# Will this change to a Trainium2 kernel pass its check?

The kernel runs 3 model parts in a row (beit, qwen317, starcoder3) on the 8 cores of one Trainium2 chip. It is written with Tile and Bass and kept as a source tree under src/, which a build step joins into one file. The check builds it, runs it in the instruction-level simulator with the race detector on, and compares the outputs with a reference. The source before the change passes.

## The change

~~~diff
--- a/src/qwen/load.py
+++ b/src/qwen/load.py
@@ -14,7 +14,7 @@
     def projection(name, lo, n, credits):
         return k.sb("q_wqkv")[:, :, lo : lo + n], rows(k, f"qwen317_w_{name}"), credits
     def gate_up(c, n, credits):
-        return k.sb("q_wgu")[:, c, n, :, :], rows(k, f"qwen317_w_{('gate', 'up')[n]}")[:, :, c * 256 : (c + 1) * 256], credits
+        return k.sb("q_wgu")[:, c, :, n * 256 : (n + 1) * 256], rows(k, f"qwen317_w_{('gate', 'up')[n]}")[:, :, c * 256 : (c + 1) * 256], credits
     out = [projection("q", 0, 256, None), gate_up(0, 0, None), gate_up(0, 1, None), gate_up(1, 0, mixed), gate_up(1, 1, mixed),
            (k.sb("q_wo")[:], rows(k, "qwen317_w_o"), normed), projection("k", 256, 128, normed), projection("v", 384, 128, normed),
            gate_up(2, 0, handed), gate_up(2, 1, handed)]
--- a/src/qwen/mlp.py
+++ b/src/qwen/mlp.py
@@ -18,8 +18,7 @@
         ordered(k, M, a, j)
         if halfway and j == FT // 2:
             halfway()
-        ps = k.bank(u % 2).rearrange("p (n c) -> p n c", n=2)
-        mm = nc.matmul(ps, k.sb(f"q_hx{a}")[:, j, :], k.sb("q_wgu")[:, c, :, j, :], start=j == 0, stop=j == FT - 1)
+        mm = nc.matmul(k.bank(u % 2), k.sb(f"q_hx{a}")[:, j, :], k.sb("q_wgu")[:, c, j, :], start=j == 0, stop=j == FT - 1)
     mm.then_inc(s["m_u"], 1)
 def up_act(k, u):
     nc, s = k.nc.scalar, k.sem
--- a/src/qwen/plan.py
+++ b/src/qwen/plan.py
@@ -3,7 +3,7 @@
 from src.common.kit import BF, F32
 from src.common.layout import ACTS, TAIL, W1, W2
 def plan():
-    weights, end = stack(W2, ("q_wqkv", (128, 16, 512), BF), ("q_wo", (128, 2, 2048), BF), ("q_wgu", (128, 3, 2, 16, 256), BF), ("q_wdown", (128, 6, 2048), BF))
+    weights, end = stack(W2, ("q_wqkv", (128, 16, 512), BF), ("q_wo", (128, 2, 2048), BF), ("q_wgu", (128, 3, 16, 512), BF), ("q_wdown", (128, 6, 2048), BF))
     assert end == ACTS
     early, end = stack(TAIL, ("q_ss", (16, 2), F32), ("q_ss_all", (128, 2), F32), ("q_cs", (128, 2, 2, 64), BF), ("q_gn", (128, 2, 128), BF))
     attn, end = stack(ACTS + 20_480, ("q_un", (128, 2, 512), F32), ("q_rope", (128, 4, 3, 64), F32), ("q_qk", (128, 2, 3, 128), BF), ("q_qkT", (128, 2, 3, 128), BF))
--- a/src/sections/second.py
+++ b/src/sections/second.py
@@ -18,10 +18,10 @@
     mlp.turn_pe(k, Q, 1)
     mlp.down_pe(k, Q, 0, lambda: mlp.turn_pe(k, Q, 2))
     q_mlp.up_pe(k, 3)
-    q_mlp.up_pe(k, 4, lambda: s_norm.sum_pe(k, 0))
+    q_mlp.up_pe(k, 4)
     mlp.turn_pe(k, Q, 3)
-    s_norm.total_pe(k, 0)
-    q_mlp.up_pe(k, 5)
+    s_norm.sum_pe(k, 0)
+    q_mlp.up_pe(k, 5, lambda: s_norm.total_pe(k, 0))
     mlp.turn_pe(k, Q, 4)
     mlp.down_pe(k, Q, 1, lambda: mlp.turn_pe(k, Q, 5))
     s_mlp.up_pe(k, 0)
@@ -40,8 +40,8 @@
         q_mlp.up_act(k, u)
     mlp.down_act(k, Q, 0)
     q_mlp.up_act(k, 3)
+    q_mlp.up_act(k, 4)
     s_norm.out_act(k, 0)
-    q_mlp.up_act(k, 4)
     s_norm.root_act(k, 0)
     k.warm("Silu", 6)
     q_mlp.up_act(k, 5)
@@ -69,9 +69,9 @@
     mlp.down_dve(k, Q, 0)
     mlp.order_dve(k, Q, 1)
     q_mlp.up_dve(k, 3)
-    s_norm.out_dve(k, 0)
     q_mlp.up_dve(k, 4)
     mlp.turn_dve(k, Q, 3)
+    s_norm.out_dve(k, 0)
     s_norm.moments_dve(k, 0)
     s_norm.norm_dve(k, 0)
     q_mlp.up_dve(k, 5)
~~~

## Review

The diff reorders s_norm and q_mlp calls in src/sections/second.py and changes the layout of q_wgu. This look reads src/sections/second.py, starting from its hunks: what is the order of calls on PE, ACT and DVE around q_mlp.up 3 to 5 and s_norm 0?

~~~text
$ cat -n src/sections/second.py | sed -n '1,80p'
1	from src.beit import tail as b_tail
2	from src.common import exchange, mlp, stream
3	from src.qwen import mlp as q_mlp
4	from src.qwen import oproj as q_oproj
5	from src.star import load as s_load
6	from src.star import mlp as s_mlp
7	from src.star import norm as s_norm
8	Q, S = q_mlp.M, s_mlp.M
9	FIRST_USED = ("q_hx0", "q_hx1", "m_tok", "s_hx0", "s_hx1", "s_bup", "q_recv", "q_y1T", "q_y1", "m_hid", "m_silu", "s_mom", "s_t", "s_h", "s_h_all", "s_wup", "s_wdown", "s_bd", "s_res", "s_part", "s_recv", "s_xa", "s_xb", "s_xr")
10	USED = (*FIRST_USED, "b_y0", "ident", "pick", "ones", "ones32", "twos32", "eps5", "eps6", "warm", "vecs2", "b_y0T", "q_recv_o", "q_h2T", "q_h2_all", "q_wgu", "q_wdown", "q_part", "q_x1T",
11	        "r_sq", "r_g", "r_tok", "r_rs")
12	def pe(k):
13	    q_mlp.up_pe(k, 0, lambda: q_oproj.sum_pe(k, 1))
14	    q_oproj.square_pe(k, 1)
15	    q_mlp.up_pe(k, 1)
16	    mlp.turn_pe(k, Q, 0)
17	    q_mlp.up_pe(k, 2)
18	    mlp.turn_pe(k, Q, 1)
19	    mlp.down_pe(k, Q, 0, lambda: mlp.turn_pe(k, Q, 2))
20	    q_mlp.up_pe(k, 3)
21	    q_mlp.up_pe(k, 4, lambda: s_norm.sum_pe(k, 0))
22	    mlp.turn_pe(k, Q, 3)
23	    s_norm.total_pe(k, 0)
24	    q_mlp.up_pe(k, 5)
25	    mlp.turn_pe(k, Q, 4)
26	    mlp.down_pe(k, Q, 1, lambda: mlp.turn_pe(k, Q, 5))
27	    s_mlp.up_pe(k, 0)
28	    s_mlp.up_pe(k, 1)
29	    s_norm.rows_pe(k, 0)
30	    mlp.turn_pe(k, S, 0)
31	    s_mlp.up_pe(k, 2, lambda: s_norm.sum_pe(k, 1))
32	    mlp.turn_pe(k, S, 1)
33	    s_norm.total_pe(k, 1)
34	    mlp.down_pe(k, S, 0, lambda: mlp.turn_pe(k, S, 2))
35	    s_norm.rows_pe(k, 1)
36	def act(k):
37	    q_oproj.rows_act(k, 1)
38	    k.warm("Silu", 3)
39	    for u in (0, 1, 2):
40	        q_mlp.up_act(k, u)
41	    mlp.down_act(k, Q, 0)
42	    q_mlp.up_act(k, 3)
43	    s_norm.out_act(k, 0)
44	    q_mlp.up_act(k, 4)
45	    s_norm.root_act(k, 0)
46	    k.warm("Silu", 6)
47	    q_mlp.up_act(k, 5)
48	    mlp.down_act(k, Q, 1)
49	    s_norm.rows_act(k, 0)
50	    k.warm("Gelu_apprx_tanh", 4)
51	    for u in (0, 1):
52	        s_mlp.up_act(k, u)
53	    s_norm.out_act(k, 1)
54	    s_mlp.up_act(k, 2)
55	    s_norm.root_act(k, 1)
56	    k.warm("Gelu_apprx_tanh", 5)
57	    mlp.down_act(k, S, 0)
58	    s_norm.rows_act(k, 1)
59	def dve(k):
60	    mlp.order_dve(k, Q, 0)
61	    q_oproj.rows_dve(k, 1)
62	    q_oproj.norm_dve(k, 1)
63	    q_mlp.up_dve(k, 0)
64	    q_mlp.up_dve(k, 1)
65	    mlp.turn_dve(k, Q, 0)
66	    q_mlp.up_dve(k, 2)
67	    mlp.turn_dve(k, Q, 1)
68	    mlp.turn_dve(k, Q, 2)
69	    mlp.down_dve(k, Q, 0)
70	    mlp.order_dve(k, Q, 1)
71	    q_mlp.up_dve(k, 3)
72	    s_norm.out_dve(k, 0)
73	    q_mlp.up_dve(k, 4)
74	    mlp.turn_dve(k, Q, 3)
75	    s_norm.moments_dve(k, 0)
76	    s_norm.norm_dve(k, 0)
77	    q_mlp.up_dve(k, 5)
78	    mlp.turn_dve(k, Q, 4)
79	    mlp.turn_dve(k, Q, 5)
80	    mlp.down_dve(k, Q, 1)
~~~

The printed lines give the order: PE runs s_norm.sum_pe(0) inside up_pe(4) and total_pe(0) before up_pe(5); ACT and DVE place out_act/out_dve before up 4. The next look reads src/qwen/mlp.py, named in the diff: which banks, semaphores and counts do up_pe, up_act and up_dve use, and where is the halfway hook placed?

~~~text
$ cat -n src/qwen/mlp.py | sed -n '1,60p'
1	from src.common import stream
2	from src.common.kit import ACT, MUL
3	from src.common.mlp import CHUNK, CHUNKS, ordered
4	from src.qwen import load
5	from src.qwen.config import FT
6	class M:
7	    arrived, gathered, input, tiles, order = "h2_in", "q_h2_all", "q_hx", FT, 0
8	    down, down_load, part, recv = "q_wdown", load.WDOWN, "q_part", "q_recv"
9	    unit, half, first, chunks, sent = 0, 0, 0, 4, 32
10	def up_pe(k, u, halfway=None):
11	    nc, s, a, c = k.nc.tensor, k.sem, u // CHUNKS, u % CHUNKS
12	    if a == 0:
13	        stream.landed(k, nc, load.GATE_UP[2 * c])
14	        stream.landed(k, nc, load.GATE_UP[2 * c + 1])
15	    if u >= 2:
16	        nc.wait_ge(s["m_h"], u - 1)
17	    for j in range(FT):
18	        ordered(k, M, a, j)
19	        if halfway and j == FT // 2:
20	            halfway()
21	        ps = k.bank(u % 2).rearrange("p (n c) -> p n c", n=2)
22	        mm = nc.matmul(ps, k.sb(f"q_hx{a}")[:, j, :], k.sb("q_wgu")[:, c, :, j, :], start=j == 0, stop=j == FT - 1)
23	    mm.then_inc(s["m_u"], 1)
24	def up_act(k, u):
25	    nc, s = k.nc.scalar, k.sem
26	    nc.wait_ge(s["m_u"], u + 1)
27	    if u >= 2:
28	        nc.wait_ge(s["m_h"], u - 1)
29	    nc.activation(k.sb("m_silu")[:, u % 2, :], k.bank(u % 2)[:, 0:CHUNK], ACT.Silu).then_inc(s["m_s"], 1)
30	def up_dve(k, u):
31	    nc, s = k.nc.vector, k.sem
32	    nc.wait_ge(s["m_s"], u + 1)
33	    if u >= 2:
34	        nc.wait_ge(s["m_t"], u - 1)
35	    nc.tensor_tensor(k.sb("m_tok")[:, u % 2, :], k.bank(u % 2)[:, CHUNK : 2 * CHUNK], k.sb("m_silu")[:, u % 2, :], MUL).then_inc(s["m_h"], 1)
~~~

src/qwen/mlp.py shows banks 0 and 1 by u % 2, gate in columns 0 to CHUNK and up above it, with the hook at j == FT // 2 before that matmul. The diff moves s_norm functions, so src/star/norm.py, imported at line 7 of second.py, follows: which banks, tiles and semaphores do sum_pe, total_pe, out_act, out_dve, root_act and moments_dve use?

~~~text
$ cat -n src/star/norm.py | sed -n '1,75p'
1	from src.common import exchange, rows
2	from src.common.consts import column
3	from src.common.counts import ROOT_STAR, STAT_STAR
4	from src.common.kit import ACT, ADD, FREE, MAX, MUL, SUB
5	from src.star.config import D, FT, WRAP
6	SEMS = ("f_p", "f_d", "f_sq", "f_x", "f_rows")
7	REMOTE = ("h3_in0", "h3_in1", "y1_in")
8	ROWS, RES = 256, 384
9	def sum_pe(k, a):
10	    nc, s = k.nc.tensor, k.sem
11	    nc.wait_ge(s[f"p_in{a}"], exchange.LANDED)
12	    nc.wait_ge(*((s["f_rows"], 2) if a else (s["root"], ROOT_STAR)))
13	    rows.add_up(k, k.bank(3), k.sb("q_recv")[:, a, :], WRAP).then_inc(s["f_p"], 1)
14	def out_dve(k, a):
15	    nc, s, y1 = k.nc.vector, k.sem, k.sb("q_y1T")[:, a, 0:256]
16	    nc.wait_ge(s["f_p"], 3 * a + 1)
17	    nc.tensor_tensor(y1, k.bank(3)[:, 0:256], k.sb("q_x1T")[:, a, :], ADD).then_inc(s["f_d"], 1)
18	    nc.wait_ge(s["f_d"], 9 * a + 1)
19	    tok = k.sb("r_tok")[:, a, :].rearrange("p (h s q) -> p s h q", h=2, q=16)
20	    halves = y1.rearrange("p (h n q) -> p h q n", h=2, q=16)
21	    nc.tensor_reduce(tok[:, 0, :, :], halves, axis=FREE, op=ADD)
22	    nc.wait_ge(s["f_sq"], a + 1)
23	    nc.tensor_reduce(tok[:, 1, :, :], k.sb("r_sq")[:, a, :].rearrange("p (h n q) -> p h q n", h=2, q=16), axis=FREE, op=ADD).then_inc(s["stat"], 1)
24	def out_act(k, a):
25	    nc, s = k.nc.scalar, k.sem
26	    nc.wait_ge(s["f_d"], 9 * a + 1)
27	    nc.activation(k.sb("r_sq")[:, a, :], k.sb("q_y1T")[:, a, 0:256], ACT.Square).then_inc(s["f_sq"], 1)
28	def order_dve(k, a):
29	    nc, s, y1 = k.nc.vector, k.sem, k.sb("q_y1T")[:, a, :]
30	    nc.tensor_copy(y1[:, 256:384], y1[:, 0:128]).then_inc(s["f_x"], 1)
31	    if a:
32	        nc.wait_ge(s["f_rows"], 2)
33	    nc.tensor_copy(k.sb("s_xa")[:].rearrange("p (t j q) -> p t j q", t=2, q=16), y1[:, 0:256].rearrange("p (j t q) -> p t j q", t=2, q=16))
34	    nc.wait_ge(s["f_x"], 2 * a + 1)
35	    nc.tensor_copy(k.sb("s_xb")[:].rearrange("p (t j q) -> p t j q", t=3, q=16), y1.rearrange("p (j t q) -> p t j q", t=3, q=16)).then_inc(s["f_x"], 1)
36	def rows_pe(k, a):
37	    nc, s, ps = k.nc.tensor, k.sem, k.bank_bf(3)
38	    nc.wait_ge(s["f_x"], 2 * a + 2)
39	    for n in range(5):
40	        src = k.sb("s_xa")[:, n * 128 : (n + 1) * 128] if n < 2 else k.sb("s_xb")[:, (n - 2) * 128 : (n - 1) * 128]
41	        t = nc.transpose(ps[:, n * 128 : (n + 1) * 128], src, k.sb("ident")[:])
42	    t.then_inc(s["f_p"], 1)
43	def total_pe(k, a):
44	    nc, s, tok = k.nc.tensor, k.sem, k.sb("r_tok")[:, a, :]
45	    nc.wait_ge(s["stat"], STAT_STAR + a + 1)
46	    nc.matmul(k.bank(3)[:, 256:288], k.sb("twos32")[:].to_broadcast([128, 128]), tok[:, 0:32], start=True, stop=False)
47	    nc.matmul(k.bank(3)[:, 256:288], k.sb("ones32")[:].to_broadcast([128, 128]), tok[:, 32:64], start=False, stop=True).then_inc(s["f_p"], 1)
48	def rows_act(k, a):
49	    nc, s = k.nc.scalar, k.sem
50	    nc.wait_ge(s["f_p"], 3 * a + 3)
51	    nc.activation(k.sb("q_y1")[:, a, :], k.bank_bf(3)[:, 0:ROWS], ACT.Copy).then_inc(s["f_rows"], 1)
52	    nc.activation(k.sb("s_xr")[:, a, :], k.bank_bf(3)[:, ROWS : ROWS + RES], ACT.Copy).then_inc(s["f_rows"], 1)
53	def rows_pool(k, a):
54	    k.nc.gpsimd.wait_ge(k.sem["f_rows"], 2 * a + 1)
55	    def place(rank):
56	        return k.y1_all[a * 128 + 16 * rank : a * 128 + 16 * rank + 16, :].rearrange("q (j c) -> j q c", j=8)
57	    exchange.to_first(k, [(place, k.sb("q_y1")[:, a, :])], "y1_in")
58	def moments_dve(k, a):
59	    nc, s, ps = k.nc.vector, k.sem, k.bank(3)
60	    mean, sq, var = (k.sb("s_mom")[:, a, n * 16 : (n + 1) * 16] for n in range(3))
61	    nc.wait_ge(s["f_p"], 3 * a + 2)
62	    nc.tensor_scalar(mean, ps[:, 256:272], 1.0 / D, 0.0, MUL, ADD).then_inc(s["f_d"], 1)
63	    nc.wait_ge(s["f_d"], 9 * a + 2)
64	    nc.tensor_tensor(sq, mean, mean, MUL).then_inc(s["f_d"], 1)
65	    nc.wait_ge(s["f_d"], 9 * a + 3)
66	    nc.scalar_tensor_tensor(var, ps[:, 272:288], 1.0 / D, sq, MUL, SUB).then_inc(s["f_d"], 1)
67	    nc.wait_ge(s["f_d"], 9 * a + 4)
68	    nc.tensor_scalar(var, var, 0.0, 0.0, MAX, ADD).then_inc(s["f_d"], 1)
69	def root_act(k, a):
70	    nc, s = k.nc.scalar, k.sem
71	    nc.wait_ge(s["f_d"], 9 * a + 5)
72	    nc.activation(k.sb("r_rs")[:, a, :], k.sb("s_mom")[:, a, 32:48], ACT.Sqrt, bias=k.sb("eps5")[:]).then_inc(s["root"], 1)
73	def norm_dve(k, a):
74	    nc, s, rs, y1 = k.nc.vector, k.sem, k.sb("r_rs")[:, a, :], k.sb("q_y1T")[:, a, 0:256]
75	    t, g, h = k.sb("s_t")[:, a, :], k.sb("r_g")[:, a, :], k.sb("s_h")[:, a, :]
~~~

src/star/norm.py shows bank 3 in use by sum_pe, out_dve, total_pe and moments_dve, with waits on p_in0, root, stat, f_p, f_d and f_sq. The moved calls now follow mlp.turn_pe(Q, 3), from src/common/mlp.py as imported in second.py: which banks, tiles and waits do turn_pe, turn_dve, down_pe and ordered use?

~~~text
$ cat -n src/common/mlp.py | sed -n '1,80p'
1	from src.common import exchange, stream
2	from src.common.kit import ACT, BF
3	CHUNKS, CHUNK = 3, 256
4	SEMS = ("m_o", "m_u", "m_s", "m_h", "m_t", "m_e", "m_d", "m_ed", "m_ea", "p_sent")
5	REMOTE = ("p_in0", "p_in1", "p_in2", "p_in3", "p_last")
6	ROWS = [("m_hid", (128, 2, 6, 128), BF), ("m_silu", (128, 2, CHUNK), BF)]
7	FIRST_BANK = 2
8	def order_dve(k, M, a):
9	    nc, s = k.nc.vector, k.sem
10	    nc.wait_ge(s[f"{M.arrived}{a}"], exchange.LANDED)
11	    if M.half and a:
12	        nc.wait_ge(s["p_sent"], M.sent)
13	    for g in range(M.tiles // 4):
14	        out = k.sb(f"{M.input}{a}")[:, 4 * g : 4 * g + 4, :].rearrange("p j (r q) -> p r j q", q=16)
15	        src = k.sb(M.gathered)[:, a, :, 64 * g : 64 * g + 64].rearrange("p r (j q) -> p r j q", q=16)
16	        nc.tensor_copy(out, src).then_inc(s["m_o"], 1)
17	def ordered(k, M, a, j):
18	    if j % 4 == 0:
19	        k.nc.tensor.wait_ge(k.sem["m_o"], M.order + M.tiles // 4 * a + j // 4 + 1)
20	def turn_pe(k, M, u):
21	    nc, s, n, a = k.nc.tensor, k.sem, M.unit + u, u // CHUNKS
22	    nc.wait_ge(s["m_h"], n + 1)
23	    nc.wait_ge(s["m_e"], n)
24	    if u % CHUNKS == 0:
25	        nc.wait_ge(s["m_ed"], (M.first + M.chunks * a) // 2)
26	    for m in range(2):
27	        t = nc.transpose(k.bank_bf(4)[:, m * 128 : (m + 1) * 128], k.sb("m_tok")[:, n % 2, m * 128 : (m + 1) * 128], k.sb("ident")[:])
28	    t.then_inc(s["m_t"], 1)
29	def turn_dve(k, M, u):
30	    nc, s, n, a, c = k.nc.vector, k.sem, M.unit + u, u // CHUNKS, u % CHUNKS
31	    nc.wait_ge(s["m_t"], n + 1)
32	    if c == 0 and M.half:
33	        nc.wait_ge(s["m_d"], M.before * (a + 1))
34	    nc.tensor_copy(k.sb("m_hid")[:, a, 2 * c : 2 * c + 2, :], k.bank_bf(4)[:, 0:CHUNK].rearrange("p (m t) -> p m t", m=2)).then_inc(s["m_e"], 1)
35	def down_pe(k, M, a, last_turn):
36	    nc, s = k.nc.tensor, k.sem
37	    for c in range(M.chunks):
38	        n = M.first + M.chunks * a + c
39	        if c >= 4:
40	            nc.wait_ge(s["m_ea" if c % 2 else "m_ed"], (n - 4) // 2 + 1)
41	        elif c == 0 and n:
42	            nc.wait_ge(s["m_ed"], n // 2)
43	            nc.wait_ge(s["m_ea"], n // 2)
44	        for m in range(6):
45	            if c == 0 and a == 0:
46	                stream.landed(k, nc, M.down_load + m)
47	            if c == 0 and m == 0:
48	                nc.wait_ge(s["m_e"], M.unit + CHUNKS * a + 2)
49	            if c == 0 and m == 4:
50	                last_turn()
51	                nc.wait_ge(s["m_e"], M.unit + CHUNKS * (a + 1))
52	            bank = FIRST_BANK if c == 0 else 4 + c % 4
53	            mm = nc.matmul(k.bank(bank), k.sb("m_hid")[:, a, m, :], k.sb(M.down)[:, m, c * 512 : (c + 1) * 512], start=m == 0, stop=m == 5)
54	        mm.then_inc(s["m_d"], 1)
55	def down_dve(k, M, a):
56	    empty(k, k.nc.vector, M, a, 0)
57	def down_act(k, M, a):
58	    empty(k, k.nc.scalar, M, a, 1)
59	def empty(k, engine, M, a, odd):
60	    s = k.sem
61	    if M.sent:
62	        engine.wait_ge(s["p_sent"], M.sent)
63	    for c in range(odd, M.chunks, 2):
64	        engine.wait_ge(s["m_d"], M.first + M.chunks * a + c + 1)
65	        out, ps = k.sb(M.part)[:, a, c * 512 : (c + 1) * 512], k.bank(4 + c % 4 if c else FIRST_BANK)
66	        if odd:
67	            engine.activation(out, ps, ACT.Copy).then_inc(s["m_ea"], 1)
68	        else:
69	            engine.tensor_copy(out, ps).then_inc(s["m_ed"], 1)
70	def down_pool_in_two(k, M, a):
71	    nc, s, n, half = k.nc.gpsimd, k.sem, M.first + M.chunks * a, M.chunks // 2
72	    for lo, hi, landed in ((0, half, f"p_in{M.half + a}"), (half, M.chunks, "p_last")):
73	        nc.wait_ge(s["m_ed"], n // 2 + (hi + 1) // 2)
74	        nc.wait_ge(s["m_ea"], n // 2 + hi // 2)
75	        at = slice(lo * 512, hi * 512)
76	        exchange.scatter(k, k.sb(M.recv)[:, a, at], k.sb(M.part)[:, a, at], "R (S q) c -> S (R q) c", landed, "p_sent")
77	def down_pool(k, M, a):
78	    nc, s, n = k.nc.gpsimd, k.sem, M.first + M.chunks * (a + 1)
79	    nc.wait_ge(s["m_ed"], n // 2)
80	    nc.wait_ge(s["m_ea"], n // 2)
~~~

src/common/mlp.py puts turn_pe in bank 4 and down_pe in bank 2 or 4 to 7, so bank 3 stays apart from them. The diff changes q_wgu in load.py, mlp.py and plan.py: where else in src are q_wgu, GATE_UP, mixed, handed, ROOT_STAR, STAT_STAR or bank 3 named?

~~~text
$ grep -rnE 'q_wgu|GATE_UP|W2\b|ROOT_STAR|STAT_STAR|bank(_bf)?\(3\)|def (bank|bank_bf|warm|landed)|"stat"\]|"root"\]|mixed|handed' src
src/qwen/mlp.py:13:        stream.landed(k, nc, load.GATE_UP[2 * c])
src/qwen/mlp.py:14:        stream.landed(k, nc, load.GATE_UP[2 * c + 1])
src/qwen/mlp.py:22:        mm = nc.matmul(ps, k.sb(f"q_hx{a}")[:, j, :], k.sb("q_wgu")[:, c, :, j, :], start=j == 0, stop=j == FT - 1)
src/qwen/attn.py:19:        ps = k.bank(3)[:, g * 256 : g * 256 + 128 * (a + 1)]
src/qwen/attn.py:56:    nc.tensor_reduce(mx, k.bank(3)[:, 0:512].rearrange("p (g r) -> p g r", g=2)[:, :, 0 : 128 * (a + 1)], axis=FREE, op=MAX, negate=True).then_inc(s["q_sd"], 1)
src/qwen/attn.py:65:        nc.activation(k.sb("q_p")[:, a, g, 0 : 128 * (a + 1)], k.bank(3)[:, g * 256 : g * 256 + 128 * (a + 1)], ACT.Exp, bias=small[:, MX + n : MX + n + 1],
src/qwen/plan.py:4:from src.common.layout import ACTS, TAIL, W1, W2
src/qwen/plan.py:6:    weights, end = stack(W2, ("q_wqkv", (128, 16, 512), BF), ("q_wo", (128, 2, 2048), BF), ("q_wgu", (128, 3, 2, 16, 256), BF), ("q_wdown", (128, 6, 2048), BF))
src/qwen/plan.py:17:    assert end == W2
src/qwen/plan.py:18:    recv2, _ = stack(W2, ("q_recv", (128, 2, 2048), BF))
src/qwen/load.py:10:GATE_UP = (WGU, WGU + 1, WGU + 2, WGU + 3, WGU2, WGU2 + 1)
src/qwen/load.py:13:    mixed, normed, handed, joined = (("a_in", 80),), (("h_in1", 16),), (("y_in1", 16), ("ss_in1", 16)), (("h2_in0", 16),)
src/qwen/load.py:17:        return k.sb("q_wgu")[:, c, n, :, :], rows(k, f"qwen317_w_{('gate', 'up')[n]}")[:, :, c * 256 : (c + 1) * 256], credits
src/qwen/load.py:18:    out = [projection("q", 0, 256, None), gate_up(0, 0, None), gate_up(0, 1, None), gate_up(1, 0, mixed), gate_up(1, 1, mixed),
src/qwen/load.py:20:           gate_up(2, 0, handed), gate_up(2, 1, handed)]
src/qwen/load.py:22:    out += [(k.sb("q_wdown")[:, m, :], down[:, m, :], handed if m < 3 else joined) for m in range(6)]
src/qwen/qkv.py:32:    nc.activation(small[:, RS + a : RS + a + 1], k.sb("q_ss_all")[:, a : a + 1], ACT.Sqrt, bias=k.sb("eps6")[:], scale=1.0 / 1024).then_inc(s["root"], 1)
src/qwen/qkv.py:35:    nc.wait_ge(s["root"], ROOT_QIN + a + 1)
src/qwen/qkv.py:48:    nc.activation(small[:, FR + 4 * a : FR + 4 * a + 3], small[:, SSU + 3 * a : SSU + 3 * a + 3], ACT.Sqrt, bias=k.sb("eps6")[:], scale=1.0 / DH).then_inc(s["root"], 1)
src/qwen/qkv.py:66:    nc.wait_ge(s["root"], ROOT_QK + a + 1)
src/qwen/oproj.py:42:        nc.wait_ge(s["root"], ROOT_QMLP + 1)
src/qwen/oproj.py:43:    rows.add_up(k, k.bank(3), k.sb("q_recv_o")[:, a, :], FT).then_inc(s["x_p"], 1)
src/qwen/oproj.py:46:    nc.wait_ge(s["stat"], STAT_QMLP + a + 1)
src/qwen/oproj.py:47:    nc.matmul(k.bank(3)[:, 256:272], k.sb("ones32")[:].to_broadcast([128, 128]), k.sb("r_tok")[:, a, 0:16], start=True, stop=True).then_inc(s["x_p"], 1)
src/qwen/oproj.py:52:    nc.tensor_tensor(x1.rearrange("p (n c) -> p n c", n=2), k.bank(3)[:, 0:256].rearrange("p (n c) -> p n c", n=2), y0, ADD).then_inc(s["x_d"], 1)
src/qwen/oproj.py:57:    nc.tensor_reduce(k.sb("r_tok")[:, a, 0:16], rows.by_token(k.sb("r_sq")[:, a, :]), axis=FREE, op=ADD).then_inc(s["stat"], 1)
src/qwen/oproj.py:63:    nc.activation(k.sb("r_rs")[:, a, :], k.bank(3)[:, 256:272], ACT.Sqrt, bias=k.sb("eps6")[:], scale=1.0 / D).then_inc(s["root"], 1)
src/qwen/oproj.py:66:    nc.wait_ge(s["root"], ROOT_QMLP + a + 1)
src/sections/second.py:10:USED = (*FIRST_USED, "b_y0", "ident", "pick", "ones", "ones32", "twos32", "eps5", "eps6", "warm", "vecs2", "b_y0T", "q_recv_o", "q_h2T", "q_h2_all", "q_wgu", "q_wdown", "q_part", "q_x1T",
src/common/kit.py:17:    def bank(self, b, n=1):
src/common/kit.py:19:    def bank_bf(self, b, n=1):
src/common/kit.py:21:    def warm(self, name, n):
src/common/stream.py:14:def landed(k, engine, n):
src/common/counts.py:2:ROOT_LN1, ROOT_LN2, ROOT_QIN, ROOT_QK, ROOT_QMLP, ROOT_STAR = 0, 5, 6, 8, 10, 12
src/common/counts.py:3:STAT_LN1, STAT_LN2, STAT_QMLP, STAT_STAR = 0, 5, 6, 8
src/common/layout.py:3:W2 = W1 + 43_520
src/common/layout.py:4:ACTS = W2 + 98_304
src/beit/tail.py:20:def bank(k, a):
src/beit/attn.py:42:def banks(k, u):
src/beit/fold.py:30:            mm = nc.matmul(k.bank(3)[:, n : n + 1], w[:, n, j, :], b[:, j : j + 1], start=j == 0, stop=j == FT - 1)
(75 lines in all)
~~~

The grep names q_wgu reads in src/qwen/mlp.py line 22 and writes in src/qwen/load.py line 17, with plan.py line 6 placing it after W2, though only 40 of 75 lines printed. src/qwen/plan.py, in the diff, follows: which addresses does it give q_wgu, q_y1T and m_hid?

~~~text
$ cat -n src/qwen/plan.py | sed -n '1,60p'
1	from src.common import mlp
2	from src.common.arena import stack
3	from src.common.kit import BF, F32
4	from src.common.layout import ACTS, TAIL, W1, W2
5	def plan():
6	    weights, end = stack(W2, ("q_wqkv", (128, 16, 512), BF), ("q_wo", (128, 2, 2048), BF), ("q_wgu", (128, 3, 2, 16, 256), BF), ("q_wdown", (128, 6, 2048), BF))
7	    assert end == ACTS
8	    early, end = stack(TAIL, ("q_ss", (16, 2), F32), ("q_ss_all", (128, 2), F32), ("q_cs", (128, 2, 2, 64), BF), ("q_gn", (128, 2, 128), BF))
9	    attn, end = stack(ACTS + 20_480, ("q_un", (128, 2, 512), F32), ("q_rope", (128, 4, 3, 64), F32), ("q_qk", (128, 2, 3, 128), BF), ("q_qkT", (128, 2, 3, 128), BF))
10	    assert end == ACTS + 30_720
11	    attn2, end = stack(ACTS + 34_816, ("q_junk", (128, 3, 128), BF), ("q_v", (128, 2, 128), BF), ("q_p", (128, 2, 2, 256), BF), ("q_pT", (128, 2, 4, 128), BF),
12	                       ("q_small", (128, 64), F32))
13	    assert end <= ACTS + 40_960
14	    attn3, end = stack(ACTS + 45_568, ("b_hg", (128, 2, 256), BF), ("q_mixT", (128, 2, 2, 128), BF))
15	    attn4, end = stack(ACTS + 49_152, ("q_tab", (128, 2, 4, 3, 64), F32))
16	    recv, end = stack(W1 + 35_328, ("q_recv_o", (128, 2, 2048), BF))
17	    assert end == W2
18	    recv2, _ = stack(W2, ("q_recv", (128, 2, 2048), BF))
19	    wide, _ = stack(ACTS, ("q_h_all", (128, 2, 8, 256), BF), ("q_h2_all", (128, 2, 8, 256), BF))
20	    turned = stack(ACTS + 8_192, ("q_hT0", (128, 16, 128), BF))[0] + stack(ACTS + 30_720, ("q_hT1", (128, 16, 128), BF))[0]
21	    inputs, _ = stack(ACTS + 28_672, ("q_hx0", (128, 16, 128), BF), ("q_hx1", (128, 16, 128), BF))
22	    tok, _ = stack(TAIL + 64, ("m_tok", (128, 2, 256), BF))
23	    part, _ = stack(ACTS, ("q_part", (128, 2, 2048), BF))
24	    acts, end = stack(ACTS + 40_960, ("q_x1T", (128, 2, 256), F32), ("q_h2T", (128, 2, 256), BF), ("q_y1T", (128, 2, 384), BF), ("q_y1", (128, 2, 256), BF),
25	                      *mlp.ROWS, ("r_sq", (128, 2, 256), F32), ("r_g", (128, 2, 384), F32), ("r_tok", (128, 2, 64), F32), ("r_rs", (128, 2, 16), F32),
26	                      ("s_mom", (128, 2, 48), F32), ("s_h", (128, 2, 384), BF))
27	    assert end <= ACTS + 58_880, end - ACTS
28	    return weights + early + attn + attn2 + attn3 + attn4 + recv + recv2 + wide + turned + inputs + tok + part + acts
~~~

The same grep puts the q_wgu loads and their credits in src/qwen/load.py lines 13 to 22, and the first hunk of the diff changes its line 17. This look asks which credits each q_wgu load carries.

~~~text
$ cat -n src/qwen/load.py | sed -n '1,40p'
1	from src.beit.load import END as BEIT_END, rows
2	from src.common.kit import MUL
3	WQ = BEIT_END
4	WGU = WQ + 1
5	WO = WGU + 4
6	WKV = WO + 1
7	WGU2 = WKV + 2
8	WDOWN = WGU2 + 2
9	END = WDOWN + 6
10	GATE_UP = (WGU, WGU + 1, WGU + 2, WGU + 3, WGU2, WGU2 + 1)
11	SEMS = ("q_small_in",)
12	def loads(k):
13	    mixed, normed, handed, joined = (("a_in", 80),), (("h_in1", 16),), (("y_in1", 16), ("ss_in1", 16)), (("h2_in0", 16),)
14	    def projection(name, lo, n, credits):
15	        return k.sb("q_wqkv")[:, :, lo : lo + n], rows(k, f"qwen317_w_{name}"), credits
16	    def gate_up(c, n, credits):
17	        return k.sb("q_wgu")[:, c, n, :, :], rows(k, f"qwen317_w_{('gate', 'up')[n]}")[:, :, c * 256 : (c + 1) * 256], credits
18	    out = [projection("q", 0, 256, None), gate_up(0, 0, None), gate_up(0, 1, None), gate_up(1, 0, mixed), gate_up(1, 1, mixed),
19	           (k.sb("q_wo")[:], rows(k, "qwen317_w_o"), normed), projection("k", 256, 128, normed), projection("v", 384, 128, normed),
20	           gate_up(2, 0, handed), gate_up(2, 1, handed)]
21	    down = rows(k, "qwen317_w_down")
22	    out += [(k.sb("q_wdown")[:, m, :], down[:, m, :], handed if m < 3 else joined) for m in range(6)]
23	    assert len(out) == END - WQ
24	    return out
25	def small_sp(k):
26	    s = k.sem["q_small_in"]
27	    for n, name in enumerate(("cos", "sin")):
28	        k.nc.sync.dma_start(out=k.sb("q_cs")[:, :, n, :], in_=k.ins[f"qwen317_{name}"][:, :].rearrange("(a p) c -> p a c", p=128)).then_inc(s, 16)
29	    for n, name in enumerate(("qn", "kn")):
30	        k.nc.sync.dma_start(out=k.sb("q_gn")[:, n, :], in_=k.ins[f"qwen317_g_{name}"][:].partition_broadcast(128)).then_inc(s, 16)
31	def tables_pool(k):
32	    nc, cs, gn, tab = k.nc.gpsimd, k.sb("q_cs"), k.sb("q_gn"), k.sb("q_tab")
33	    nc.wait_ge(k.sem["o_d"], 13)
34	    nc.wait_ge(k.sem["q_small_in"], 64)
35	    for t in range(4):
36	        half = slice(0, 64) if t in (0, 3) else slice(64, 128)
37	        for n, heads in enumerate((slice(0, 2), slice(2, 3))):
38	            shape = [128, 2, 2 - n, 64]
39	            c = cs[:, :, t % 2, :].unsqueeze(2).to_broadcast(shape)
40	            g = gn[:, n, half].unsqueeze(1).unsqueeze(1).to_broadcast(shape)
~~~

plan.py gives q_wgu chunks of 16,384 bytes in either layout and puts m_hid and q_y1T in disjoint ranges; load.py gives both halves of each chunk equal credits. plan.py places tiles with stack, so which other stack calls, including those of the sections before and after, place tiles in the bytes of q_wgu?

~~~text
$ grep -rnE 'stack\(|^(W1|ACTS|TAIL|[A-Z0-9_]+ = (W|A|T)[A-Z0-9]*)' src
src/qwen/plan.py:6:    weights, end = stack(W2, ("q_wqkv", (128, 16, 512), BF), ("q_wo", (128, 2, 2048), BF), ("q_wgu", (128, 3, 2, 16, 256), BF), ("q_wdown", (128, 6, 2048), BF))
src/qwen/plan.py:8:    early, end = stack(TAIL, ("q_ss", (16, 2), F32), ("q_ss_all", (128, 2), F32), ("q_cs", (128, 2, 2, 64), BF), ("q_gn", (128, 2, 128), BF))
src/qwen/plan.py:9:    attn, end = stack(ACTS + 20_480, ("q_un", (128, 2, 512), F32), ("q_rope", (128, 4, 3, 64), F32), ("q_qk", (128, 2, 3, 128), BF), ("q_qkT", (128, 2, 3, 128), BF))
src/qwen/plan.py:11:    attn2, end = stack(ACTS + 34_816, ("q_junk", (128, 3, 128), BF), ("q_v", (128, 2, 128), BF), ("q_p", (128, 2, 2, 256), BF), ("q_pT", (128, 2, 4, 128), BF),
src/qwen/plan.py:14:    attn3, end = stack(ACTS + 45_568, ("b_hg", (128, 2, 256), BF), ("q_mixT", (128, 2, 2, 128), BF))
src/qwen/plan.py:15:    attn4, end = stack(ACTS + 49_152, ("q_tab", (128, 2, 4, 3, 64), F32))
src/qwen/plan.py:16:    recv, end = stack(W1 + 35_328, ("q_recv_o", (128, 2, 2048), BF))
src/qwen/plan.py:18:    recv2, _ = stack(W2, ("q_recv", (128, 2, 2048), BF))
src/qwen/plan.py:19:    wide, _ = stack(ACTS, ("q_h_all", (128, 2, 8, 256), BF), ("q_h2_all", (128, 2, 8, 256), BF))
src/qwen/plan.py:20:    turned = stack(ACTS + 8_192, ("q_hT0", (128, 16, 128), BF))[0] + stack(ACTS + 30_720, ("q_hT1", (128, 16, 128), BF))[0]
src/qwen/plan.py:21:    inputs, _ = stack(ACTS + 28_672, ("q_hx0", (128, 16, 128), BF), ("q_hx1", (128, 16, 128), BF))
src/qwen/plan.py:22:    tok, _ = stack(TAIL + 64, ("m_tok", (128, 2, 256), BF))
src/qwen/plan.py:23:    part, _ = stack(ACTS, ("q_part", (128, 2, 2048), BF))
src/qwen/plan.py:24:    acts, end = stack(ACTS + 40_960, ("q_x1T", (128, 2, 256), F32), ("q_h2T", (128, 2, 256), BF), ("q_y1T", (128, 2, 384), BF), ("q_y1", (128, 2, 256), BF),
src/qwen/load.py:4:WGU = WQ + 1
src/qwen/load.py:5:WO = WGU + 4
src/qwen/load.py:6:WKV = WO + 1
src/qwen/load.py:7:WGU2 = WKV + 2
src/qwen/load.py:8:WDOWN = WGU2 + 2
src/qwen/load.py:9:END = WDOWN + 6
src/main.py:43:        rows, end = arena.stack(CONSTS, *consts.rows())
src/common/arena.py:17:def stack(offset, *rows):
src/common/layout.py:2:W1 = 3_328
src/common/layout.py:3:W2 = W1 + 43_520
src/common/layout.py:4:ACTS = W2 + 98_304
src/common/layout.py:5:TAIL = ACTS + 66_176
src/beit/plan.py:5:    weights, _ = stack(W1, ("b_toep", (128, 2, 1152), BF), ("b_wqkv", (128, 3, 8, 128), BF), ("b_wo", (128, 8, 1024), BF),
src/beit/plan.py:7:    folded, _ = stack(W1 + 35_328, ("b_wf", (128, 3, 8, 128), BF), ("b_bvb", (128, 128), F32), ("b_vrow", (1, 128), F32), ("b_one", (1, 128), F32),
src/beit/plan.py:9:    weights2, _ = stack(ACTS + 40_960, ("b_p", (128, 3, 640), BF))
src/beit/plan.py:10:    packs, _ = stack(ACTS + 55_296, ("vec_rows0", (128, 128), BF), ("vec_rows1", (128, 128), BF), ("vec_rows2", (128, 128), BF))
src/beit/plan.py:11:    first, _ = stack(ACTS, ("b_x", (128, 5, 1024), BF), ("b_hT", (128, 8, 640), BF))
src/beit/plan.py:12:    attn, end = stack(ACTS + 20_480, ("b_qT", (128, 2, 640), BF), ("b_kT", (128, 640), BF), ("b_v", (128, 5, 128), BF),
src/beit/plan.py:15:    ring, _ = stack(ACTS + 30_720, ("b_h", (128, 5, 1024), BF))
src/beit/plan.py:16:    mlp, _ = stack(ACTS, ("b_h2T_all", (128, 8, 8, 80), BF), ("b_recv", (128, 5, 1024), BF), ("b_part", (128, 5, 1024), BF),
src/beit/plan.py:18:    keep, end = stack(ACTS + 40_960, ("b_x1", (80, 1024), F32), ("b_xb", (80, 1024), F32), ("b_bo", (80, 1024), BF),
src/star/plan.py:5:    up, end = stack(W1, ("s_wup", (128, 24, 768), BF), ("s_bd", (128, 384), BF), ("s_res", (128, 2, 384), F32),
src/star/plan.py:8:    recv, end = stack(W2 + 8_192, ("s_recv", (128, 2, 3072), BF), ("s_y2", (128, 2, 384), BF), ("s_t", (128, 2, 256), F32))
src/star/plan.py:10:    down, _ = stack(W2 + 24_576, ("s_wdown", (128, 6, 3072), BF))
src/star/plan.py:11:    outs, end = stack(W2 + 73_728, ("y2_sb0", (128, 8, 384), BF), ("y2_sb1", (128, 8, 384), BF))
src/star/plan.py:13:    wide, end = stack(ACTS + 16_384, ("s_h_all", (128, 2, 8, 384), BF), ("s_part", (128, 2, 3072), BF))
(43 lines in all)
~~~

The same plan lines leave open how an issued load is ordered and what landed waits for, and the grep pointed to landed at src/common/stream.py line 14. How are loads issued over the queues, and does a load with credit None still wait for the earlier tenant of its bytes?

~~~text
$ cat -n src/common/stream.py | sed -n '1,50p'
1	from src.common.sems import RING
2	RUN = 512
3	def names():
4	    return [f"ring{n}" for n in range(RING)]
5	def issue(k, loads, first, first_short=1 << 30):
6	    sp = k.nc.sync
7	    for n, (out, src, credit) in enumerate(loads, first):
8	        if n >= RING:
9	            sp.wait_ge(k.sem[f"ring{n % RING}"], 16 * (n // RING))
10	        long = n >= first_short and len(src.shape) == 2 and src.shape[1] > RUN
11	        for name, count in credit or ():
12	            sp.wait_ge(k.sem[name], count)
13	        sp.dma_start(out=out, in_=src, max_dma_last_dim=RUN if long else None).then_inc(k.sem[f"ring{n % RING}"], 16)
14	def landed(k, engine, n):
15	    engine.wait_ge(k.sem[f"ring{n % RING}"], 16 * (n // RING + 1))
~~~

The stack lines put s_wdown at W2 + 24,576, where q_wgu starts, and stream.py shows issue waiting for a ring count and for listed credits. src/star/load.py, imported at line 5 of second.py, follows: which semaphore counts release the s_wdown loads, and do they cover up_pe 3 to 5?

~~~text
$ cat -n src/star/load.py | sed -n '1,50p'
1	from src.beit.load import rows
2	from src.common.mlp import CHUNK, CHUNKS
3	from src.qwen.load import END as QWEN_END
4	WUP = QWEN_END
5	LATE = WUP + CHUNKS
6	BUP = LATE + 1
7	BDOWN = BUP + 1
8	WDOWN = BDOWN + 1
9	END = WDOWN + 2 * CHUNKS
10	LAST = 23
11	def loads(k):
12	    out, up = [], rows(k, "starcoder3_w_up")
13	    for c in range(CHUNKS):
14	        at = slice(c * CHUNK, (c + 1) * CHUNK)
15	        out.append((k.sb("s_wup")[:, 0:LAST, at], up[:, 0:LAST, at], (("u_m", 4), ("h2_in0", 16))))
16	    out.append((k.sb("s_wup")[:, LAST, :], up[:, LAST, :], (("x_p", 3),)))
17	    out.append((k.sb("s_bup")[0:1, :], k.ins["starcoder3_b_up"][:].unsqueeze(0), (("m_o", 8),)))
18	    bias = k.ins["starcoder3_b_down"][:].rearrange("(j c) -> j c", j=8)
19	    out.append((k.sb("s_bd")[:], bias.unsqueeze(1).to_broadcast([8, 16, 384]), None))
20	    down = rows(k, "starcoder3_w_down")
21	    windows = (("m_u", 4), ("p_in0", 16)), (("m_u", 5),), (("m_u", 6),)
22	    for m in range(2 * CHUNKS):
23	        out.append((k.sb("s_wdown")[:, m, :], down[:, m, :], windows[m // 2]))
24	    assert len(out) == END - WUP
25	    return out
~~~

src/star/load.py releases s_wdown at m_u 4, 5 and 6 in pairs of slices, which are the counts after up_pe 3, 4 and 5. The stack lines left src/beit/plan.py truncated, and chunk 0 loads carry credit None, so do beit tiles lie in the bytes of q_wgu or of m_hid row 1?

~~~text
$ cat -n src/beit/plan.py | sed -n '1,30p'
1	from src.common.arena import stack
2	from src.common.kit import BF, F32
3	from src.common.layout import ACTS, TAIL, W1
4	def plan():
5	    weights, _ = stack(W1, ("b_toep", (128, 2, 1152), BF), ("b_wqkv", (128, 3, 8, 128), BF), ("b_wo", (128, 8, 1024), BF),
6	                       ("b_wup", (128, 8, 512), BF), ("b_wdown", (128, 4, 1024), BF))
7	    folded, _ = stack(W1 + 35_328, ("b_wf", (128, 3, 8, 128), BF), ("b_bvb", (128, 128), F32), ("b_vrow", (1, 128), F32), ("b_one", (1, 128), F32),
8	                      ("b_kb", (128, 1), F32))
9	    weights2, _ = stack(ACTS + 40_960, ("b_p", (128, 3, 640), BF))
10	    packs, _ = stack(ACTS + 55_296, ("vec_rows0", (128, 128), BF), ("vec_rows1", (128, 128), BF), ("vec_rows2", (128, 128), BF))
11	    first, _ = stack(ACTS, ("b_x", (128, 5, 1024), BF), ("b_hT", (128, 8, 640), BF))
12	    attn, end = stack(ACTS + 20_480, ("b_qT", (128, 2, 640), BF), ("b_kT", (128, 640), BF), ("b_v", (128, 5, 128), BF),
13	                      ("b_pT", (128, 2, 640), BF), ("b_mix", (128, 5, 128), BF), ("b_gb", (128, 2, 8), BF), ("b_g32", (128, 8), F32))
14	    assert end <= ACTS + 30_720
15	    ring, _ = stack(ACTS + 30_720, ("b_h", (128, 5, 1024), BF))
16	    mlp, _ = stack(ACTS, ("b_h2T_all", (128, 8, 8, 80), BF), ("b_recv", (128, 5, 1024), BF), ("b_part", (128, 5, 1024), BF),
17	                   ("b_hidT", (128, 4, 640), BF), ("b_h2", (80, 1024), BF), ("b_h2T", (128, 8, 80), BF))
18	    keep, end = stack(ACTS + 40_960, ("b_x1", (80, 1024), F32), ("b_xb", (80, 1024), F32), ("b_bo", (80, 1024), BF),
19	                      ("b_lsa", (80, 1024), BF), ("b_mixo", (80, 1024), BF), ("b_mixT", (128, 8, 80), BF), ("b_bv", (128, 128), BF),
20	                      ("b_xown", (80, 1024), BF), ("b_bn", (128, 5, 2, 6), F32), ("b_mv", (128, 5, 2), F32), ("b_rs", (128, 5), F32),
21	                      ("b_nmax", (128, 10), F32), ("b_sum", (128, 10), F32), ("b_rec", (128, 10), F32), ("b_q8", (128, 1), F32),
22	                      ("b_bdl", (128, 8), F32), ("b_lsmT", (128, 8), F32), ("b_xbT", (128, 5, 8, 16), F32), ("b_y0T", (128, 5, 128), BF),
23	                      ("b_ytmp", (128, 2, 8, 16), F32), ("b_ysq", (128, 2, 128), BF), ("b_y0", (128, 5, 128), BF))
24	    assert end <= TAIL, end - ACTS
25	    return weights + weights2 + packs + folded + first + attn + ring + mlp + keep
~~~

src/beit/plan.py ends its W1 stack at W2 (4,608 + 6,144 + 16,384 + 8,192 + 8,192 = 43,520), below q_wgu; b_xb precedes m_hid row 1, its last use unprinted. second.py was printed to line 80: what do the DVE remainder, Pool and SP place around chain 0, and could any of them block?

~~~text
$ cat -n src/sections/second.py | sed -n '80,140p'
80	    mlp.down_dve(k, Q, 1)
81	    mlp.order_dve(k, S, 0)
82	    s_norm.order_dve(k, 0)
83	    mlp.turn_dve(k, S, 0)
84	    s_norm.out_dve(k, 1)
85	    mlp.turn_dve(k, S, 1)
86	    s_norm.moments_dve(k, 1)
87	    mlp.turn_dve(k, S, 2)
88	    s_norm.norm_dve(k, 1)
89	    mlp.down_dve(k, S, 0)
90	    s_norm.order_dve(k, 1)
91	    mlp.order_dve(k, S, 1)
92	def pool(k):
93	    q_oproj.norm_pool(k, 1)
94	    b_tail.rows_pool(k)
95	    mlp.down_pool(k, Q, 0)
96	    s_norm.norm_pool(k, 0)
97	    mlp.down_pool(k, Q, 1)
98	    s_norm.rows_pool(k, 0)
99	    s_mlp.bias_pool(k, 0)
100	    s_norm.norm_pool(k, 1)
101	    mlp.down_pool(k, S, 0)
102	    s_norm.rows_pool(k, 1)
103	    s_mlp.bias_pool(k, 1)
104	def sp(k):
105	    sp = k.nc.sync
106	    stream.issue(k, s_load.loads(k), s_load.WUP, s_load.WUP)
107	    for name, count in (("m_ed", 7), ("m_ea", 7), ("f_p", 6)):
108	        sp.wait_ge(k.sem[name], count)
109	    sp.nop().then_inc(k.sem["end2"], 1)
110	    exchange.first_waits(k, sp, {"y0_in": 5, "y1_in": 2})
111	    sp.nop().then_inc(k.sem["end2"], 1)
~~~

The last lines show Pool running down_pool(Q, 0), then norm_pool(0), then down_pool(Q, 1), and SP issuing the star loads in one queue; no item there needs up_pe 5 ahead of total_pe. The bodies of norm_pool, norm_dve past line 75 and kit.py's warm stay unread. Does the check agree that the changed kernel keeps its orders, layout and values?

## Verdict

1. The change stores gate and up side by side in q_wgu, and moves s_norm chain 0 later.
2. Layout: a chunk stays 16 x 512 x 2 = 16,384 bytes. Both halves of a chunk share credits (load.py 18-20), and up_pe waits for both (mlp.py 13-14). Columns 0:256 remain gate, as up_act reads; down_pe line 53 already writes a 512-wide bank.
3. Memory: s_wdown covers W2 + 24,576 to 61,440. Its slice pairs wait for m_u 4, 5 and 6; pair two ends at 49,152 within chunk 1, pair three at 61,440 within chunk 2. Beit weights end at W2.
4. Bank 3: turn_pe uses bank 4, down_pe 2 and 4 to 7, up_pe 0 and 1. sum_pe still waits for root 12, total_pe for stat 9.
5. Blocking weighs most: up_pe(5) halts halfway for stat. That needs out_dve, after turn_dve 3 (turn_pe 3 is ahead), and out_act, after up_act 4 (m_u 5 is already due). moments, root_act and norm follow without needing up_pe(5)'s end. Pool's norm_pool(0) precedes down_pool(Q, 1) as before.
6. Counts: f_p, m_u and m_t keep their order of increments. up 4 and turn 3 no longer follow p_in0; m_h, m_t and m_e guard their tiles.
7. Open: the last use of b_xb under m_hid row 1, oproj.py's waits and unread norm lines; likely harmless, since row 0 chain work came earlier.

Forecast: passes.

## The check

~~~text
tile_stack_beit_qwen317_starcoder3.py: 37 modules, 1741 lines
Relative error of output 0 in the simulator: 3.366e-03
Relative error of output 1 in the simulator: 4.791e-03
Relative error of output 2 in the simulator: 5.373e-03
1 passed
~~~

## What the pass rests on

The changed kernel passed, with three outputs within 5.373e-03. The verdict rested on up_pe(5) stopping halfway for stat, so the order on ACT of out_act(0) ahead of up_act(5) is the choice tested. Does the kernel stop when up_act(5) is issued before out_act(0), and which semaphores does the message name?

In src/sections/second.py ACT issues s_norm.out_act(k, 0) before q_mlp.up_act(k, 5). The new hook stops PE halfway through up_pe(5), where total_pe waits for stat to reach 9; out_dve raises it after f_sq, which out_act raises. With up_act(5) first, ACT waits for m_u 6, which the last matmul of up_pe(5) raises. PE then waits for DVE at stat, DVE for ACT at f_sq, and ACT for PE at m_u, so each core should stop for ever.

~~~diff
--- a/src/sections/second.py
+++ b/src/sections/second.py
@@ -41,10 +41,10 @@
     mlp.down_act(k, Q, 0)
     q_mlp.up_act(k, 3)
     q_mlp.up_act(k, 4)
+    q_mlp.up_act(k, 5)
     s_norm.out_act(k, 0)
     s_norm.root_act(k, 0)
     k.warm("Silu", 6)
-    q_mlp.up_act(k, 5)
     mlp.down_act(k, Q, 1)
     s_norm.rows_act(k, 0)
     k.warm("Gelu_apprx_tanh", 4)
~~~

Deadlock, likely in the run and not at the build: PE waits for stat at 9, DVE for f_sq at 1 and ACT for m_u at 6, with no outputs compared.

~~~text
tile_stack_beit_qwen317_starcoder3.py: 37 modules, 1741 lines
E   concourse.bass_interp.DeadlockException: Deadlock detected!
Core 5 deadlocked waiting for Sem199 (f_d), sem=1 is_ge 9 in I-3595
Core 5 deadlocked waiting for Sem189 (m_u), sem=5 is_ge 6 in I-2632
Core 5 deadlocked waiting for Sem200 (f_sq), sem=0 is_ge 1 in I-2723
Core 5 deadlocked waiting for Sem109 (stat), sem=8 is_ge 9 in I-2364
Core 5 deadlocked waiting for Sem189 (m_u), sem=5 is_ge 6 in I-1871
(cores stuck: [0, 1, 2, 3, 4, 5, 6, 7]; every core's waits and its program are in check.log)
1 failed
~~~

## Why

In src/sections/second.py the changed PE enters total_pe halfway through up_pe(5) and waits there for stat 9. DVE raises stat in out_dve after waiting for f_sq, which ACT raises in out_act(0). The change keeps out_act(0) before up_act(5), which waits for m_u 6, raised by the last matmul of up_pe(5). The run with up_act(5) moved first bears this out: core 5 hung at stat 8 of 9, f_sq 0 of 1 and m_u 5 of 6. It does not isolate the new hook, since the old source also ran total_pe before up_pe(5) ended, nor does it test the values of the q_wgu layout. In these runs up_act(5) ahead of out_act(0) left ACT, PE and DVE waiting on one another; out_act(0) ahead of up_act(5) passed.

Read before the verdict: src/sections/second.py:1-80, src/qwen/mlp.py:1-60, src/star/norm.py:1-75, src/common/mlp.py:1-80, src/qwen/plan.py:1-60, src/qwen/load.py:1-40, src/common/stream.py:1-50, src/star/load.py:1-50, src/beit/plan.py:1-30, src/sections/second.py:80-140.
